# Will this change to a Trainium2 kernel pass its check?

The kernel runs 3 model parts in a row (bertl, mixerl, mpt1b) on the 8 cores of one Trainium2 chip. It is written with Tile and Bass and kept as a source tree under src/, which a build step joins into one file. The check builds it, runs it in the instruction-level simulator with the race detector on, and compares the outputs with a reference. The source before the change passes.

## The change

~~~diff
--- a/src/bertl/outproj.py
+++ b/src/bertl/outproj.py
@@ -26,7 +26,7 @@
         m = s.dve.mark(nc.vector.tensor_tensor(out=a[sn][:rows, c], in0=a.pairs[pair][:rows, n, :], in1=a["xb" + g][:, c], op=ALU.add))
         marks.append(norms.half_stats(k, a[f"ln{i}"], n, a[sn][:rows, c], m))
     k.free[2 * pair] = k.free[2 * pair + 1] = m
-    mean, r, m = norms.rstd(k, a[f"ln{i}"], rows, EPS, *marks)
+    mean, r, _, m = norms.moments(k, a[f"ln{i}"], rows, EPS, *marks)
     marks = []
     for n in range(2):
         c = slice(n * 512, (n + 1) * 512)
--- a/src/bertl/secondnorm.py
+++ b/src/bertl/secondnorm.py
@@ -25,7 +25,7 @@
             m = s.dve.mark(nc.vector.tensor_tensor(out=x, in0=a.pairs[SUMS][:rows, n, :], in1=x, op=ALU.add))
             marks.append(norms.half_stats(k, ln, n, x, m))
         s.ends(m, a.pairs[SUMS])
-        mean, r, m = norms.rstd(k, ln, rows, EPS, *marks)
-        m = norms.affine(k, s.dve, y0[:], a[tn][:rows], a[sn][:rows], mean, r, a["r_gm"][:rows], a["r_bm"][:rows], m)
+        mean, r, m, p = norms.moments(k, ln, rows, EPS, *marks)
+        m = norms.affine(k, s.dve, y0[:], a[tn][:rows], a[sn][:rows], mean, r, a["r_gm"][:rows], a["r_bm"][:rows], m, p)
         s.ends(m, ln, a[tn], a[sn], y0, a["r_gm"], a["r_bm"])
 
--- a/src/common/consts.py
+++ b/src/common/consts.py
@@ -13,6 +13,7 @@
         s.ends(s.pool.mark(nc.gpsimd.memset(a["bv"][:], 0.0)), a["bv"])
         s.ends(s.dve.mark(nc.vector.memset(a["ones"][:], 1.0)), a["ones"])
         s.ends(s.dve.mark(nc.vector.memset(a["v"][:], 1.0)), a["v"])
+        s.ends(s.dve.mark(nc.vector.memset(a["power"][:], -0.5)), a["power"])
 def other_heads(k):
     nc, a, m = k.nc, k.a, None
     with Section(k, "other_heads") as s:
--- a/src/common/norms.py
+++ b/src/common/norms.py
@@ -1,28 +1,22 @@
-from src.common.ctx import ALU, I32
-GUESS = float(0x5F3759DF - (1 << 22))
-STEPS = (-1.50088, -1.5000006)
+from src.common.ctx import ALU
 def half_stats(k, ln, h, src, *after):
     s = k.s
     s.dve.wait(*after)
     return s.dve.mark(k.nc.vector.bn_stats(out=ln[: src.shape[0], 6 * h : 6 * h + 6], in_=src))
-def rstd(k, ln, rows, eps, *after):
-    s, v = k.s, k.nc.vector
-    mean, var, half, t, y = (ln[:rows, i : i + 1] for i in range(12, 17))
+def moments(k, ln, rows, eps, *after):
+    s = k.s
+    mean, var, v, r = (ln[:rows, i : i + 1] for i in (12, 13, 14, 16))
     s.dve.wait(*after)
-    s.dve.wait(s.dve.mark(v.bn_aggr(out=ln[:rows, 12:14], in_=ln[:rows, 0:12].rearrange("p (c s) -> p c s", s=6))))
-    s.dve.wait(s.dve.mark(v.tensor_scalar(out=half, in0=var, scalar1=0.5, scalar2=eps / 2, op0=ALU.mult, op1=ALU.add)))
-    m = s.dve.mark(v.tensor_scalar(out=y.bitcast(I32), in0=half.bitcast(I32), scalar1=-0.5, scalar2=GUESS, op0=ALU.mult, op1=ALU.add))
-    for step in STEPS:
-        s.dve.wait(m)
-        s.dve.wait(s.dve.mark(v.tensor_scalar(out=t, in0=y, scalar1=y, scalar2=half, op0=ALU.mult, op1=ALU.mult)))
-        m = s.dve.mark(v.scalar_tensor_tensor(out=y, in0=t, scalar=step, in1=y, op0=ALU.add, op1=ALU.mult))
-    return mean, y, m
+    m = s.dve.mark(k.nc.vector.bn_aggr(out=ln[:rows, 12:14], in_=ln[:rows, 0:12].rearrange("p (c s) -> p c s", s=6)))
+    s.pool.wait(m)
+    s.pool.wait(s.pool.mark(k.nc.gpsimd.tensor_scalar(out=v, in0=var, scalar1=eps, scalar2=None, op0=ALU.add)))
+    return mean, r, m, s.pool.mark(k.nc.gpsimd.tensor_tensor(out=r, in0=v, in1=k.a["power"][:rows], op=ALU.pow))
 def center(k, line, out, src, mean, r, *after):
     line.wait(*after)
     return line.mark(line.eng.tensor_scalar(out=out, in0=src, scalar1=mean, scalar2=r, op0=ALU.subtract, op1=ALU.mult))
-def affine(k, line, out, t, src, mean, r, gain, bias, *after):
-    line.wait(*after)
+def affine(k, line, out, t, src, mean, r, gain, bias, m=None, p=None):
+    line.wait(m)
     m = line.mark(line.eng.scalar_tensor_tensor(out=t, in0=src, scalar=mean, in1=gain, op0=ALU.subtract, op1=ALU.mult))
-    line.wait(m)
+    line.wait(m, p)
     return line.mark(line.eng.scalar_tensor_tensor(out=out, in0=t, scalar=r, in1=bias, op0=ALU.mult, op1=ALU.add))
 
--- a/src/common/plan.py
+++ b/src/common/plan.py
@@ -12,6 +12,7 @@
 }
 for _i, (_n, _w) in enumerate((("rows_of", 8), ("rows_tile", 1), ("rows_index", 1))):
     PLAN[_n] = (512 + 32 * _i, (128, _w), I32, 0, 0)
+PLAN["power"] = (640, (128, 1), F32, 0, 5)
 for _i in range(8):
     PLAN[f"ln{_i}"] = (3616 + 96 * _i, (128, 24), F32, 0, 5)
 
--- a/src/mixerl/channelnorm.py
+++ b/src/mixerl/channelnorm.py
@@ -12,7 +12,7 @@
             c = slice(n * 512, (n + 1) * 512)
             m = s.dve.mark(nc.vector.tensor_tensor(out=a["x1m"][:, c], in0=a["ot"][:, c], in1=a["y0A"][:, c], op=ALU.add))
             marks.append(norms.half_stats(k, ln, n, a["x1m"][:, c], m))
-        mean, r, m = norms.rstd(k, ln, 96, EPS, *marks)
+        mean, r, _, m = norms.moments(k, ln, 96, EPS, *marks)
         for n in range(2):
             c = slice(n * 512, (n + 1) * 512)
             m = norms.center(k, s.dve, a["n1"][:, c], a["x1m"][:, c], mean, r, m)
--- a/src/mixerl/tokennorm.py
+++ b/src/mixerl/tokennorm.py
@@ -1,17 +1,13 @@
 from src.common import norms
-from src.common.ctx import ALU
 from src.common.section import Section
 from src.mixerl.config import EPS
 def norm(k):
-    a, v = k.a, k.nc.vector
+    a = k.a
     x, ln = a["y0A"], a["ln4"]
     with Section(k, "token_norm") as s:
         marks = [norms.half_stats(k, ln, n, x[:, n * 512 : (n + 1) * 512]) for n in range(2)]
-        mean, r, m = norms.rstd(k, ln, 96, EPS, *marks)
-        m = norms.center(k, s.dve, a["h"][:], x[:], mean, r, m)
-        for row, op in (("r_gt", ALU.mult), ("r_bt", ALU.add)):
-            s.dve.wait(m)
-            m = s.dve.mark(v.tensor_tensor(out=a["h"][:], in0=a["h"][:], in1=a[row][:], op=op))
+        mean, r, m, p = norms.moments(k, ln, 96, EPS, *marks)
+        m = norms.affine(k, s.dve, a["h"][:], a["t"][:96], x[:], mean, r, a["r_gt"][:], a["r_bt"][:], m, p)
         s.makes(m, a["h"])
-        s.ends(m, x, ln, a["r_gt"], a["r_bt"])
+        s.ends(m, x, ln, a["t"], a["r_gt"], a["r_bt"])
 
--- a/src/mpt1b/norm.py
+++ b/src/mpt1b/norm.py
@@ -5,7 +5,7 @@
     a, s = k.a, k.s
     x, ln = a["y1"], a["ln6"]
     marks = [norms.half_stats(k, ln, n, x[:64, n * 512 : (n + 1) * 512], made[n]) for n in range(2)]
-    mean, r, m = norms.rstd(k, ln, 64, EPS, *marks)
+    mean, r, _, m = norms.moments(k, ln, 64, EPS, *marks)
     m = norms.center(k, s.dve, a["pn"][:64], x[:64], mean, r, m)
     s.ends(m, ln, a["pn"])
     return m
~~~

## Review

The diff adds tile "power" at offset 640 in src/common/plan.py with phases 0 to 5, and new GPSIMD work in norms.moments. Which other tiles in src/common/plan.py lie near byte 640?

~~~text
$ cat -n src/common/plan.py | sed -n '1,70p'
1	from src.common.ctx import BF, F32, I32
2	PLAN = {
3	    "ident": (0, (128, 128), BF, 0, 5),
4	    "ones": (256, (128, 128), BF, 0, 5),
5	    "selA": (1024, (128, 6, 96), BF, 0, 5),
6	    "selB": (2176, (128, 4, 64), BF, 0, 5),
7	    "s16": (2688, (128, 16), BF, 0, 5),
8	    "vecs0": (2816, (22, 128), BF, 0, 0),
9	    "vecs1": (3072, (46, 128), BF, 0, 2),
10	    "cols0": (3328, (128, 22), F32, 0, 3),
11	    "cols1": (3424, (128, 46), F32, 0, 5),
12	}
13	for _i, (_n, _w) in enumerate((("rows_of", 8), ("rows_tile", 1), ("rows_index", 1))):
14	    PLAN[_n] = (512 + 32 * _i, (128, _w), I32, 0, 0)
15	for _i in range(8):
16	    PLAN[f"ln{_i}"] = (3616 + 96 * _i, (128, 24), F32, 0, 5)
~~~

The diff puts "power" at 640 to 644, above rows_index at 576 and below selA at 1024, so no clash inside this file; the meaning of the last two numbers is not shown. Which lines read PLAN, and where are tiles placed or registered, and who else names "power" or moments?

~~~text
$ grep -rnE 'PLAN|power|phase|tensor_free|alloc|tile_pool|rstd|"cols1"|norms\.|"consts"|consts\.' src
src/mpt1b/norm.py:7:    marks = [norms.half_stats(k, ln, n, x[:64, n * 512 : (n + 1) * 512], made[n]) for n in range(2)]
src/mpt1b/norm.py:8:    mean, r, m = norms.rstd(k, ln, 64, EPS, *marks)
src/mpt1b/norm.py:9:    m = norms.center(k, s.dve, a["pn"][:64], x[:64], mean, r, m)
src/mpt1b/plan.py:2:PLAN = {
src/mpt1b/plan.py:12:    PLAN[f"pwd{_i}"] = (_at, (128, 8, 512), BF, 4, 5)
src/mpt1b/plan.py:14:    PLAN[f"pwu{_i}"] = (150016 + 16384 * _i, (128, 16, 512), BF, 2, 5)
src/mpt1b/plan.py:16:    PLAN[f"prp{_i}"] = (100864 + 1024 * _i, (128, 512), BF, 5, 5)
src/mpt1b/plan.py:17:    PLAN[f"ppart{_i}"] = (109056 + 1024 * _i, (128, 512), BF, 5, 5)
src/mpt1b/plan.py:18:    PLAN[f"y2_{_i}"] = (67584 + 1024 * _i, (16, 512), BF, 5, 5)
src/mpt1b/fold.py:8:    g0, g1 = (a["cols1"][:, COL["g_m"] + j : COL["g_m"] + j + 1] for j in (f, f + 8))
src/mpt1b/fold.py:13:        s.ends(m, w, tmp, a["cols1"])
src/bertl/secondnorm.py:26:            marks.append(norms.half_stats(k, ln, n, x, m))
src/bertl/secondnorm.py:28:        mean, r, m = norms.rstd(k, ln, rows, EPS, *marks)
src/bertl/secondnorm.py:29:        m = norms.affine(k, s.dve, y0[:], a[tn][:rows], a[sn][:rows], mean, r, a["r_gm"][:rows], a["r_bm"][:rows], m)
src/bertl/plan.py:2:PLAN = {
src/bertl/plan.py:47:    PLAN["r_" + _n] = (67584 + 2048 * _i, (96, 1024), BF, 0, 4 if _n in ("gm", "bm") else 2)
src/bertl/plan.py:49:    PLAN[f"p{_i}"] = (109056 + 2048 * _i, (128, 2, 512), BF, 1, 1)
src/bertl/plan.py:50:PLAN["ls"] = (117248, (128, 512), F32, 1, 1)
src/bertl/plan.py:51:PLAN["rec"] = (119296, (128, 512), F32, 1, 1)
src/bertl/plan.py:53:    PLAN[f"x{_j}"] = (109056 + 2048 * _j, (128, 1024), BF, 0, 0)
src/bertl/plan.py:55:    PLAN[f"part{_j}"] = (109056 + 2048 * _j, (128, 1024), BF, 2, 3)
src/bertl/plan.py:56:    PLAN[f"rp{_j}"] = (121344 + 2048 * _j, (128, 1024), BF, 1, 3)
src/bertl/plan.py:58:    PLAN[f"part{6 + _j}"] = (43008 + 2048 * _j, (128, 1024), BF, 3, 4)
src/bertl/plan.py:59:    PLAN[f"rp{6 + _j}"] = (100864 + 2048 * _j, (128, 1024), BF, 4, 4)
src/bertl/outproj.py:27:        marks.append(norms.half_stats(k, a[f"ln{i}"], n, a[sn][:rows, c], m))
src/bertl/outproj.py:29:    mean, r, m = norms.rstd(k, a[f"ln{i}"], rows, EPS, *marks)
src/bertl/outproj.py:33:        marks.append(norms.center(k, s.dve, a["nrm" + g][:, c], a[sn][:rows, c], mean, r, m))
src/bertl/residual.py:18:        m = norms.affine(k, s.dve, x, t, x, mean, r, a["r_ga"][:rows], a["r_bab"][:rows])
src/schedule.py:25:    k.a = Arena(tc.nc, plan_of([plan.PLAN, bertl_plan.PLAN, mixerl_plan.PLAN, mpt1b_plan.PLAN]))
src/schedule.py:32:        consts.matrices(k)
src/schedule.py:34:        consts.other_heads(k)
src/schedule.py:46:    cols, col = ("cols0", bertl.COL["b_up"]) if layer == "bertl" else ("cols1", mixerl.COL["b_c0up"])
src/schedule.py:83:                consts.columns(k, "vecs1", "cols1", 6)
src/schedule.py:84:                consts.selectors(k)
src/common/section.py:20:        self.sets = [{n: tc.alloc_semaphore(f"{n}_{i}") for n in names} for i in range(3)]
src/common/arena.py:25:            assert last < first2 or last2 < first, f"{name} [{lo}, {hi}) and {name2} [{lo2}, {hi2}) share bytes in one phase"
src/common/arena.py:30:        self.pairs = [nc.alloc_psum_tensor(f"pair{i}", [128, 2, 512], F32) for i in range(4)]
src/common/arena.py:34:            self.placed[name] = self.nc.alloc_sbuf_tensor_at(name, list(shape), dt, offset=BASE + off)
src/common/stream.py:5:        self.rings = {n: [k.tc.alloc_semaphore(f"load{n}_{i}") for i in range(n)] for n in (HEAD, DRIP)}
src/common/stream.py:7:        self.soft = k.tc.alloc_semaphore("load_soft")
(61 lines in all)
~~~

The last grep pointed to src/schedule.py:25, where the plans are joined, to src/common/arena.py:25, which asserts against shared bytes, and to section.py:20 for semaphores. Which order do the sections in src/schedule.py follow, and where does token_norm stand?

~~~text
$ cat -n src/schedule.py | sed -n '18,97p'
18	from src.mpt1b import config as mpt1b
19	from src.mpt1b import finish as mpt1b_finish
20	from src.mpt1b import fold, norm
21	from src.mpt1b import loads as mpt1b_loads
22	from src.mpt1b import plan as mpt1b_plan
23	def run(tc, ins, outs):
24	    k = Ctx(tc, ins, outs)
25	    k.a = Arena(tc.nc, plan_of([plan.PLAN, bertl_plan.PLAN, mixerl_plan.PLAN, mpt1b_plan.PLAN]))
26	    k.sems, k.stream = Sems(tc), stream.Stream(k)
27	    k.every = [tc.nc.dram_tensor(f"every{i}", list(o.shape), BF) for i, o in enumerate(outs)]
28	    with tc.manual_schedule():
29	        tc.nc.scalar.preload_act_table_set("natural_log_exp_and_others")
30	        bertl_loads.head(k)
31	        rows.table(k)
32	        consts.matrices(k)
33	        bertl_loads.value_bias(k)
34	        consts.other_heads(k)
35	        bertl_loads.own_rows(k)
36	        bertl_loads.rest(k)
37	        bertl_loads.vectors(k, "vecs1", mixerl.VECS)
38	        mixerl_loads.weights(k)
39	        k.pid = tc.nc.sync.partition_id()
40	        first_link(k)
41	        second_link(k)
42	        third_link(k)
43	        fourth_link(k)
44	def up(k, w, x, hid, m, layer):
45	    k.stream.drip()
46	    cols, col = ("cols0", bertl.COL["b_up"]) if layer == "bertl" else ("cols1", mixerl.COL["b_c0up"])
47	    mlp.up(k, k.a[w], k.a[x], k.a[hid], m, k.a[cols], col)
48	def down(k, w, hid, j, part):
49	    k.stream.drip()
50	    mlp.down(k, k.a[w], k.a[hid], j, k.a[part])
51	def send_part(k, link, dst, src):
52	    link.scatter(k.a[dst][:], k.a[src][:], "R (S q) n -> S (R q) n", S=8)
53	def first_link(k):
54	    a = k.a
55	    with Link(k, "attention", 4, [a[n][:] for n in ("recvA", "recvB", "allxA0", "allxA1")]) as link:
56	        group_a(k)
57	        link.scatter(a["recvA"][:], a["mixA"][:], "R p S t -> S p R t")
58	        warm(k, 8, 3)
59	        outproj.project_a(k)
60	        group_b(k, lambda k: outproj.flip(k, "A"))
61	        first = link.gather(a["allxA0"][:], a["x1TA"][:, 0], "R p k t -> S p R k t", hold=None)
62	        link.scatter(a["recvB"][:], a["mixB"][:], "R p S t -> S p R t")
63	        k.nc.scalar.preload_act_table_set("gelu_apprx_tanh_and_others")
64	        residual.keep(k, "A")
65	        warm(k, 12, 0)
66	        link.landed(first)
67	        link.gather(a["allxA1"][:], a["x1TA"][:, 1], "R p k t -> S p R k t", hold=True)
68	        for m in range(3):
69	            up(k, "wu", "allxA0", "hidA0", m, "bertl")
70	        outproj.project_b(k)
71	        up(k, "wu", "allxA0", "hidA0", 3, "bertl")
72	def second_link(k):
73	    a = k.a
74	    outs = [a[n][:] for n in ("allxB", *(f"rp{j}" for j in range(6)), "ht", "ot")]
75	    with Link(k, "tokens", 10, [*outs, k.every[0][0:768, :]]) as link:
76	        mpt1b_loads.up(k)
77	        for j in range(6):
78	            for m in range(2 * j, 2 * j + 2) if j < 2 else ():
79	                up(k, "wu", "allxA1", "hidA1", m, "bertl")
80	            if j == 1:
81	                outproj.flip_b(k)
82	                link.gather(a["allxB"][:], a["x1TB"][:], "R p k t -> S p R k t")
83	                consts.columns(k, "vecs1", "cols1", 6)
84	                consts.selectors(k)
85	                residual.keep(k, "B")
86	            down(k, "wd", f"hidA{j // 3}", j % 3, f"part{j}")
87	            send_part(k, link, f"rp{j}", f"part{j}")
88	        up(k, "wu", "allxB", "hidB", 0, "bertl")
89	        for tiles in ([0, 1, 2, 3], [4], [5]):
90	            secondnorm.add_up(k, "A", tiles)
91	        secondnorm.second_norm(k, "A")
92	        tokennorm.norm(k)
93	        link.scatter(a["ht"][:], a["h"][:], "R (j q) (S c) -> S (R q) j c", S=8, q=16)
94	        for m in range(1, 4):
95	            up(k, "wu", "allxB", "hidB", m, "bertl")
96	        warm(k, 4, 0)
97	        for j in (6, 7):
~~~

The last grep pointed to semaphores allocated in three sets at src/common/section.py:20. How do mark, wait, makes and ends work in src/common/section.py, and which engines' increments share a semaphore?

~~~text
$ cat -n src/common/section.py | sed -n '1,80p'
1	class Line:
2	    def __init__(self, section, eng, sem):
3	        self.section, self.eng, self.sem, self.n, self.seen = section, eng, sem, 0, {}
4	    def mark(self, inst):
5	        inst.then_inc(self.sem, 1)
6	        self.n += 1
7	        return self, self.n
8	    def wait(self, *marks):
9	        for m in marks:
10	            if isinstance(m, list):
11	                self.wait(*m)
12	            elif m is not None and m[0].section is self.section and self.seen.get(m[0], 0) < m[1]:
13	                self.eng.wait_ge(m[0].sem, m[1])
14	                self.seen[m[0]] = m[1]
15	    def last(self):
16	        return (self, self.n) if self.n else None
17	class Sems:
18	    def __init__(self, tc):
19	        names = ("pe", "act", "dve", "pool")
20	        self.sets = [{n: tc.alloc_semaphore(f"{n}_{i}") for n in names} for i in range(3)]
21	        self.turn = 0
22	    def take(self):
23	        self.turn += 1
24	        return self.sets[self.turn % len(self.sets)]
25	class Section:
26	    def __init__(self, k, name):
27	        self.k, self.name = k, name
28	    def __enter__(self):
29	        nc, sems = self.k.nc, self.k.sems.take()
30	        self.pe = Line(self, nc.tensor, sems["pe"])
31	        self.act = Line(self, nc.scalar, sems["act"])
32	        self.dve = Line(self, nc.vector, sems["dve"])
33	        self.pool = Line(self, nc.gpsimd, sems["pool"])
34	        self.done, self.sole, self.rest = {}, set(), []
35	        self.k.s = self
36	        self.guard = self.k.tc.tile_critical(name=self.name, done=self.done)
37	        self.guard.__enter__()
38	        return self
39	    def ends(self, mark, *tensors):
40	        if mark[0].section is self:
41	            self.rest.append((mark, tensors))
42	    def makes(self, mark, *tensors):
43	        self.sole.add((mark[0], mark[1]))
44	        self._list(mark, tensors)
45	    def _list(self, mark, tensors):
46	        self.done.setdefault((mark[0].sem, mark[1]), []).extend(t[:] for t in tensors)
47	    def __exit__(self, *exc):
48	        if exc[0] is None:
49	            for (line, n), tensors in self.rest:
50	                if (line, n) in self.sole:
51	                    if (line, line.n) in self.sole:
52	                        line.wait(line.last())
53	                        line.mark(line.eng.nop())
54	                    n = line.n
55	                self._list((line, n), tensors)
56	            for line in (self.pe, self.act, self.dve, self.pool):
57	                if line.n:
58	                    self.done.setdefault((line.sem, line.n), [])
59	        return self.guard.__exit__(*exc)
~~~

Line.wait skips marks of other sections, and done lists the tensors given to makes, and to ends with a mark of the same section, while the moments users never list "power". src/schedule.py:57, 61, 62, 66, 67, 87 and 93 use Link scatter, gather with hold and landed, between sections that now carry GPSIMD work. GPSIMD order could block: how are those links issued and waited for in src/common/exchange.py?

~~~text
$ cat -n src/common/exchange.py | sed -n '1,75p'
1	from src.common import layout
2	class Link:
3	    def __init__(self, k, name, sends, outs):
4	        self.k, self.name, self.n = k, name, 0
5	        self.guard = k.tc.collective(replica_groups=layout.GROUPS, shared_outs=outs, sems=sends)
6	    def __enter__(self):
7	        self.cc = self.guard.__enter__()
8	        self.k.link = self
9	        return self
10	    def __exit__(self, *exc):
11	        assert exc[0] or self.n == len(self.cc.sems), (self.name, self.n)
12	        return self.guard.__exit__(*exc)
13	    def take(self):
14	        self.n += 1
15	        return self.cc.sems[self.n - 1]
16	    def _send(self, out, in_, hold, **word):
17	        sem = self.take()
18	        inc = self.cc.remote_dma_broadcast_einops(out, in_, remote_sem=sem, **word)
19	        if hold is not None:
20	            self.cc.wait_inc(sem, inc, acquire=[out], block_collective=hold)
21	        return sem, inc, out
22	    def landed(self, send):
23	        sem, inc, out = send
24	        self.cc.wait_inc(sem, inc, acquire=[out], block_collective=True)
25	    def scatter(self, out, in_, pattern, hold=False, **sizes):
26	        return self._send(out, in_, hold, rearrange=pattern, sizes=sizes or None)
27	    def gather(self, out, in_, pattern, hold=False, **sizes):
28	        return self._send(out, in_, hold, repeat=pattern, sizes=sizes or None)
~~~

The section lines show that semaphore sets rotate over three sections and that line order is per engine. The diff changes the marks in src/bertl/outproj.py and drops one of them. Which sections call the changed norm in outproj, do they already use s.pool, and which tiles do they end?

~~~text
$ cat -n src/bertl/outproj.py | sed -n '1,80p'
1	from src.bertl.config import COL, EPS, GROUPS, ROWS
2	from src.bertl.scores import rows
3	from src.common import norms
4	from src.common.ctx import ALU
5	from src.common.flip import flip_rows
6	from src.common.section import Section
7	def _project(k, g, between=lambda: None):
8	    nc, a, s = k.nc, k.a, k.s
9	    rows, pair, marks = GROUPS[g][1], ROWS[g][3], []
10	    for n in range(2):
11	        between() if n else None
12	        bank = a.pairs[pair][:rows, n, :]
13	        for r in range(8):
14	            mm = nc.tensor.matmul(bank, lhsT=a["recv" + g][:, r, :], rhs=a["wo"][:, r, n * 512 : (n + 1) * 512], start=r == 0, stop=r == 7)
15	        marks.append(s.pe.mark(mm))
16	    s.ends(marks[1], a["recv" + g], a["wo"])
17	    return marks
18	def _norm(k, g, made):
19	    nc, a, s = k.nc, k.a, k.s
20	    rows = GROUPS[g][1]
21	    sn, _, i, pair = ROWS[g]
22	    marks = []
23	    for n in range(2):
24	        c = slice(n * 512, (n + 1) * 512)
25	        s.dve.wait(made[n])
26	        m = s.dve.mark(nc.vector.tensor_tensor(out=a[sn][:rows, c], in0=a.pairs[pair][:rows, n, :], in1=a["xb" + g][:, c], op=ALU.add))
27	        marks.append(norms.half_stats(k, a[f"ln{i}"], n, a[sn][:rows, c], m))
28	    k.free[2 * pair] = k.free[2 * pair + 1] = m
29	    mean, r, m = norms.rstd(k, a[f"ln{i}"], rows, EPS, *marks)
30	    marks = []
31	    for n in range(2):
32	        c = slice(n * 512, (n + 1) * 512)
33	        marks.append(norms.center(k, s.dve, a["nrm" + g][:, c], a[sn][:rows, c], mean, r, m))
34	    s.ends(marks[1], a["xb" + g], a[sn], a[f"ln{i}"])
35	    return marks
36	def flip(k, g):
37	    a, s = k.a, k.s
38	    rows, pair = GROUPS[g][1], ROWS[g][3]
39	    x1T = a["x1T" + g]
40	    out = (lambda f: x1T[:, :, f, :]) if g == "A" else (lambda f: x1T[:, f, :])
41	    for m in flip_rows(k, a["nrm" + g][:], rows, pair, [(slice(0, rows), out)], a["cols0"], COL["g_a"], COL["b_a"])[0]:
42	        s.makes(m, x1T)
43	        s.ends(m, a.pairs[pair], a["cols0"])
44	    s.ends(s.pe.last(), a["nrm" + g], a["ident"])
45	def project_a(k):
46	    a = k.a
47	    with Section(k, "project_a") as s:
48	        made = _project(k, "A", lambda: rows(k, bank=2))
49	        s.ends(k.free[2], a["q0"], a["q1"], a.pairs[1])
50	        s.ends(s.pe.last(), a["nm"], a["ident"])
51	        m = _norm(k, "A", made)[1]
52	        s.ends(m, a["nrmA"], a.pairs[ROWS["A"][3]])
53	def project_b(k):
54	    a = k.a
55	    with Section(k, "project_b") as s:
56	        m = _norm(k, "B", _project(k, "B"))[1]
57	        s.ends(m, a["nrmB"], a.pairs[ROWS["B"][3]])
58	def flip_b(k):
59	    with Section(k, "flip_b"):
60	        flip(k, "B")
~~~

The schedule shows the order of links; the diff now uses a["t"] with 96 rows in token_norm, whose phase range was not shown, and reads "r_gt" and "r_bt" there. Where is "t" placed, who uses it, and which lines use gpsimd or s.pool?

~~~text
$ grep -rnE '"t"|"t[AB]?"|tn\b|gpsimd|pool\.|\.placed|"r_g|"ln|ln\{|tile_critical|67584|"y0' src
src/mpt1b/norm.py:6:    x, ln = a["y1"], a["ln6"]
src/mpt1b/plan.py:18:    PLAN[f"y2_{_i}"] = (67584 + 1024 * _i, (16, 512), BF, 5, 5)
src/bertl/secondnorm.py:19:    sn, tn, i, _ = ROWS[g]
src/bertl/secondnorm.py:20:    ln, y0 = a[f"ln{2 + i}"], a["y0" + g]
src/bertl/secondnorm.py:29:        m = norms.affine(k, s.dve, y0[:], a[tn][:rows], a[sn][:rows], mean, r, a["r_gm"][:rows], a["r_bm"][:rows], m)
src/bertl/secondnorm.py:30:        s.ends(m, ln, a[tn], a[sn], y0, a["r_gm"], a["r_bm"])
src/bertl/config.py:7:ROWS = {"A": ("s", "t", 0, 3), "B": ("s2", "t2", 1, 2)}
src/bertl/plan.py:12:    "y0B": (86016, (64, 1024), BF, 4, 5),
src/bertl/plan.py:19:    "t": (137728, (128, 1024), F32, 1, 3),
src/bertl/plan.py:44:    "y0A": (209408, (96, 1024), BF, 2, 4),
src/bertl/plan.py:47:    PLAN["r_" + _n] = (67584 + 2048 * _i, (96, 1024), BF, 0, 4 if _n in ("gm", "bm") else 2)
src/bertl/outproj.py:27:        marks.append(norms.half_stats(k, a[f"ln{i}"], n, a[sn][:rows, c], m))
src/bertl/outproj.py:29:    mean, r, m = norms.rstd(k, a[f"ln{i}"], rows, EPS, *marks)
src/bertl/outproj.py:34:    s.ends(marks[1], a["xb" + g], a[sn], a[f"ln{i}"])
src/bertl/loads.py:22:    k.stream.load(k.a["bv"], [(k.a["bv"][0:1, :], k.ins["bertl_b_v"][:].unsqueeze(0))], k.nc.gpsimd)
src/bertl/residual.py:14:    sn, tn, i, _ = ROWS[g]
src/bertl/residual.py:15:    mean, r = a[f"ln{i}"][:rows, 12:13], a[f"ln{i}"][:rows, 16:17]
src/bertl/residual.py:16:    x, t = a[sn][:rows], a[tn][:rows]
src/bertl/residual.py:18:        m = norms.affine(k, s.dve, x, t, x, mean, r, a["r_ga"][:rows], a["r_bab"][:rows])
src/bertl/residual.py:19:        s.ends(m, a[sn], a[tn], a[f"ln{i}"], a["r_ga"], a["r_bab"])
src/schedule.py:107:        rows_out(k, link, 0, 0, 6, a["y0A"][:])
src/schedule.py:114:            link.gather(a[f"alln{c}"][:], a[f"n1T{c}"][:], "R p k t -> S p R k t", hold=True)
src/schedule.py:123:                up(k, "cwu", f"alln{name[0]}", f"mhid{name[0]}", name[1], "mixerl")
src/schedule.py:159:                rows_out(k, link, 0, 6, 10, a["y0B"][:])
src/common/section.py:33:        self.pool = Line(self, nc.gpsimd, sems["pool"])
src/common/section.py:36:        self.guard = self.k.tc.tile_critical(name=self.name, done=self.done)
src/common/arena.py:29:        self.nc, self.plan, self.placed = nc, plan, {}
src/common/arena.py:32:        if name not in self.placed:
src/common/arena.py:34:            self.placed[name] = self.nc.alloc_sbuf_tensor_at(name, list(shape), dt, offset=BASE + off)
src/common/arena.py:35:        return self.placed[name]
src/common/home.py:16:                k.nc.gpsimd.dma_start(out=out, in_=in_)
src/common/stream.py:18:        sem = self.soft if queue is k.nc.gpsimd else self.rings[self.ring][self._next(self.ring)[0]]
src/common/stream.py:20:        with k.tc.tile_critical(name=f"load{self.n}", done={(sem, 16 * len(parts)): [tensor[:]]}):
src/common/stream.py:25:        with self.k.tc.tile_critical(name=f"load{self.n}", done={(self.soft, 16): [t[:] for t in tensors]}):
src/common/stream.py:36:        with k.tc.tile_critical(name=f"load{self.n}", done=done):
src/common/stream.py:54:            with k.tc.tile_critical(name=f"load{self.n}", done={(sem, 16): [tensor[:]]}):
src/common/rows.py:9:        m = s.pool.mark(nc.gpsimd.iota(of[:], pattern=[[Q, CORES]], base=0, channel_multiplier=1))
src/common/rows.py:17:    pid = nc.gpsimd.partition_id()
src/common/rows.py:19:        s.ends(s.pool.mark(nc.gpsimd.tensor_copy(out=a["rows_index"][:], in_=a["rows_of"][:, bass.ds(pid, 1)])), a["rows_of"], a["rows_index"])
src/common/rows.py:22:        k.stream.indirect([tensor, a["rows_index"]], lambda: nc.gpsimd.indirect_dma_start(
(57 lines in all)
~~~

"t" lies at 137728 in phases 1 to 3 and src/common/exchange.py:20 and 24 call wait_inc with block_collective, but no engine is shown. Open: what GPSIMD work may stand among the sends, and how an undeclared "power" read is ordered. Which lines of the libraries define collective, wait_inc, block_collective and tile_critical?

~~~text
$ grep -rnE 'block_collective|def collective|def wait_inc|def tile_critical|remote_sem|shared_outs' lib/concourse
(library or docs, not printed)
~~~

The grep did not show the Tile collective itself, but pointed to lib/concourse/open_sends.py at line 656, a message about wait_inc with block_collective and GPSIMD waits. Hazard: new pool instructions while a send is open. What does open_sends.py refuse near that line, and does ordinary GPSIMD compute count?

~~~text
$ cat -n lib/concourse/open_sends.py | sed -n '595,672p'
(library or docs, not printed)
~~~

The lines build a refusal message for a reset of the descriptor rings at a point where a send counting on its own local_sem may still be reading them, because some path lacks a GPSIMD wait on that send's count; they did not show ordinary GPSIMD compute as a counted step. Open is whether pool work in channel_norm or the mpt norm can stand ahead of a send it needs. From src/schedule.py:93, what order do the later sends and norm sections have?

~~~text
$ cat -n src/schedule.py | sed -n '96,162p'
96	        warm(k, 4, 0)
97	        for j in (6, 7):
98	            down(k, "wd", "hidB", j - 6, f"part{j}")
99	        warm(k, 7, 0)
100	        tokenmix.up(k)
101	        tokenmix.down(k)
102	        link.scatter(a["ot"][:], a["o2"][:], "R (S q) j c -> S (j q) (R c)", hold=True, S=8, q=16)
103	        for j in (8, 9):
104	            down(k, "wd", "hidB", j - 6, f"part{j}")
105	        warm(k, 10, 0)
106	        channelnorm.norm(k)
107	        rows_out(k, link, 0, 0, 6, a["y0A"][:])
108	def third_link(k):
109	    a = k.a
110	    outs = ("alln0", "alln1", *(f"mrp{j}" for j in range(6)), *(f"rp{j}" for j in range(6, 10)), "palln")
111	    with Link(k, "channels", 13, [a[n][:] for n in outs]) as link:
112	        channelnorm.flip(k)
113	        for c in range(2):
114	            link.gather(a[f"alln{c}"][:], a[f"n1T{c}"][:], "R p k t -> S p R k t", hold=True)
115	        channelnorm.keep(k)
116	        warm(k, 28, 0)
117	        for j in range(6, 10):
118	            send_part(k, link, f"rp{j}", f"part{j}")
119	        mpt1b_loads.down(k)
120	        folds, copies = iter(range(16)), iter(range(6))
121	        def unit(name, n_folds):
122	            if isinstance(name, tuple):
123	                up(k, "cwu", f"alln{name[0]}", f"mhid{name[0]}", name[1], "mixerl")
124	            else:
125	                down(k, "cwd", f"mhid{name // 4}", name % 4, f"mpart{name}")
126	                if name < 4:
127	                    send_part(k, link, f"mrp{name}", f"mpart{name}")
128	            for j in islice(copies, 1):
129	                copy_out(k, 0, j)
130	            for _ in range(n_folds):
131	                fold.fold(k, next(folds))
132	        for m in range(4):
133	            unit((0, m), 2)
134	        unit((1, 0), 1)
135	        for j in range(4):
136	            unit(j, 1)
137	        for m in range(1, 4):
138	            unit((1, m), 1)
139	        secondnorm.add_up(k, "B", [6, 7, 8, 9])
140	        finish.finish(k, 0, lambda made: norm.norm(k, made))
141	        unit(4, 0)
142	        unit(5, 0)
143	        norm.flip(k)
144	        link.gather(a["palln"][:], a["pnT"][:], "R p k t -> S p R k t", hold=True)
145	        for j in (4, 5):
146	            send_part(k, link, f"mrp{j}", f"mpart{j}")
147	        mpt1b_finish.odd_rows(k)
148	        warm(k, 8, 0)
149	def fourth_link(k):
150	    a = k.a
151	    every = [k.every[0][768:1280, :], k.every[1][:, :], k.every[2][:, :]]
152	    secondnorm.second_norm(k, "B")
153	    with Link(k, "mpt", 18, [a[f"prp{i}"][:] for i in range(8)] + every) as link:
154	        for m in range(8):
155	            k.stream.drip()
156	            mlp.up(k, a[f"pwu{m // 4}"], a["palln"], a["phid"], m, None, 0, wm=m % 4)
157	            if m == 3:
158	                finish.finish(k, 1)
159	                rows_out(k, link, 0, 6, 10, a["y0B"][:])
160	                rows_out(k, link, 1, 0, 6, a["y1"][:])
161	        copies = iter([*((0, j) for j in range(6, 10)), *((1, j) for j in range(6))])
162	        for i, (g, n) in enumerate(mpt1b.PIECES):
~~~

The schedule lines shown so far leave the bytes open: Arena asserts where tiles share bytes in one phase, and "power" takes 640 to 644 in phases 0 to 5 while "t" is used in token_norm. Which entries of the plan files and which arena lines decide both?

~~~text
$ grep -rnE ': \(|PLAN\[|assert|BASE|with Section|for _\w+(, _\w+)? in|vector.memset' src
src/mpt1b/norm.py:7:    marks = [norms.half_stats(k, ln, n, x[:64, n * 512 : (n + 1) * 512], made[n]) for n in range(2)]
src/mpt1b/norm.py:14:    with Section(k, "mpt_flip") as s:
src/mpt1b/norm.py:19:                mm = nc.tensor.matmul(bank[:, n * 64 : (n + 1) * 64], lhsT=a["pn"][:64, f : f + 128], rhs=a["ident"][:64, :64], start=True, stop=True)
src/mpt1b/plan.py:3:    "odd": (6144, (16, 2, 1024), BF, 4, 5),
src/mpt1b/plan.py:4:    "palln": (127488, (128, 8, 8, 32), BF, 4, 5),
src/mpt1b/plan.py:5:    "fold0": (137728, (128, 512), F32, 4, 4),
src/mpt1b/plan.py:6:    "fold1": (139776, (128, 512), F32, 4, 4),
src/mpt1b/plan.py:7:    "phid": (96768, (128, 8, 2, 128), BF, 5, 5),
src/mpt1b/plan.py:8:    "pn": (117248, (96, 1024), BF, 5, 5),
src/mpt1b/plan.py:9:    "pnT": (119296, (128, 8, 32), BF, 5, 5),
src/mpt1b/plan.py:11:for _i, _at in enumerate((187904, 196096, 51200, 59392)):
src/mpt1b/plan.py:12:    PLAN[f"pwd{_i}"] = (_at, (128, 8, 512), BF, 4, 5)
src/mpt1b/plan.py:13:for _i in range(2):
src/mpt1b/plan.py:14:    PLAN[f"pwu{_i}"] = (150016 + 16384 * _i, (128, 16, 512), BF, 2, 5)
src/mpt1b/plan.py:15:for _i in range(8):
src/mpt1b/plan.py:16:    PLAN[f"prp{_i}"] = (100864 + 1024 * _i, (128, 512), BF, 5, 5)
src/mpt1b/plan.py:17:    PLAN[f"ppart{_i}"] = (109056 + 1024 * _i, (128, 512), BF, 5, 5)
src/mpt1b/plan.py:18:    PLAN[f"y2_{_i}"] = (67584 + 1024 * _i, (16, 512), BF, 5, 5)
src/mpt1b/fold.py:9:    with Section(k, f"fold{i}") as s:
src/mpt1b/finish.py:6:    with Section(k, "odd_rows") as s:
src/mpt1b/finish.py:20:    with Section(k, f"finish_p{i}") as s:
src/bertl/secondnorm.py:8:    with Section(k, "add_up" + g) as s:
src/bertl/secondnorm.py:12:                rhs = a[f"rp{j}"][:, n * 512 : (n + 1) * 512]
src/bertl/secondnorm.py:21:    with Section(k, "second_norm" + g) as s:
src/bertl/secondnorm.py:24:            x = a[sn][:rows, n * 512 : (n + 1) * 512]
src/bertl/config.py:3:GROUPS = {"A": (range(6), 96), "B": (range(6, 10), 64)}
src/bertl/config.py:7:ROWS = {"A": ("s", "t", 0, 3), "B": ("s2", "t2", 1, 2)}
src/bertl/inproj.py:14:            mm = nc.tensor.matmul(bank[:, n * 128 : (n + 1) * 128], lhsT=x[:, f::8], rhs=a["ident"][:], start=True, stop=True)
src/bertl/inproj.py:57:            lhsT = a[f"xT{b}"][:, f, (t0 + t) * 128 : (t0 + t + 1) * 128]
src/bertl/inproj.py:58:            out = bank[:, t * 128 : (t + 1) * 128]
src/bertl/plan.py:3:    "part": (4384, (128, 10, 2, 2), F32, 0, 1),
src/bertl/plan.py:4:    "bv": (4544, (128, 128), BF, 0, 0),
src/bertl/plan.py:5:    "neg": (4800, (128, 10, 2), F32, 0, 0),
src/bertl/plan.py:6:    "wo": (34816, (128, 8, 1024), BF, 0, 2),
src/bertl/plan.py:7:    "hidB": (38912, (128, 4, 4, 128), BF, 3, 3),
src/bertl/plan.py:8:    "wu": (51200, (128, 8, 512), BF, 0, 3),
src/bertl/plan.py:9:    "wd": (59392, (128, 4, 1024), BF, 0, 3),
src/bertl/plan.py:10:    "recvA": (86016, (128, 8, 96), BF, 0, 1),
src/bertl/plan.py:11:    "recvB": (87552, (128, 8, 64), BF, 0, 2),
src/bertl/plan.py:12:    "y0B": (86016, (64, 1024), BF, 4, 5),
(173 lines in all)
~~~

Open beside the bytes: Section passes a name and done, but no list of reads, to tile_critical at src/common/section.py:36, so the undeclared read of "power" and the new "pool" counts depend on the library. Which lines in the stub explain done, dependencies and semaphores of a critical?

~~~text
$ grep -rnE '[Cc]ritical.*(read|wait|depend|done|semaphore|engine|clear|reset)|done.*(semaphore|tensor|release)' lib/concourse/tile_rust.pyi
(library or docs, not printed)
~~~

The last look in the stub printed one comment line, 673, on waiting for a tile_critical without done; it did not show how undeclared reads are ordered. The schedule showed each norm section placed before the sends that use its result. Does the check accept the GPSIMD work among the links, with the library's side left open?

## Verdict

1. The change computes the reciprocal root on GPSIMD through ALU.pow instead of on DVE, adds the constant "power", and makes token_norm write "t".
2. Order inside a section: before, DVE waited on its own marks. Now GPSIMD waits for the bn_aggr mark, then for its own add, and center, or affine where it is given p, waits for the pow mark before reading r; the affine of src/bertl/residual.py:18 is given no mark and reads r in a later section. The DVE mark that ends ln follows that wait, and section.py:56-58 lists the pool count as well.
3. Bytes: "power" takes 640 to 644; rows_index starts at 576 and selA at 1024 in src/common/plan.py. "t" at 137728 spans phases 1 to 3 and fold0 there is phase 4; arena.py:25 asserts when bytes are shared in one phase. The mixerl plan was not read, so this stays partly open. token_norm ends "t".
4. The read of "power" is in no ends list. Its memset is listed in consts; how Tile orders the undeclared read was not seen. Open, likely harmless because the memset is early and final.
5. Heaviest risk: GPSIMD order against the links. The recvA scatter stands ahead of project_a (schedule.py:57-59), the gather of allxA0 after it, recvB's scatter and the blocking allxA1 gather ahead of project_b (62-70), and ot's scatter ahead of channel_norm (102-106). Each section needs sends already issued on every core, so no cycle appears. This is likely, not closed.
6. Likely outcome: passes.

Forecast: passes.

## The check

~~~text
tile_stack_bertl_mixerl_mpt1b.py: 41 modules, 1363 lines
Relative error of output 0 in the simulator: 3.098e-03
Relative error of output 1 in the simulator: 4.518e-03
Relative error of output 2 in the simulator: 5.270e-03
1 passed
~~~

## What the pass rests on

The run answered the last question: the changed kernel passed, with relative errors 3.098e-03, 4.518e-03 and 5.270e-03. The diff of src/common/norms.py shows that affine, where it is given p, takes r from GPSIMD and joins it to DVE at the second wait. Does the check notice when that wait keeps m but loses p?

In affine of src/common/norms.py, line.wait(m, p) is what makes DVE wait for the GPSIMD pow that writes r, column 16 of the ln tile, before the second scalar_tensor_tensor reads r. The wait for m covers DVE's own first operation. Without p, second_norm and token_norm read r while nothing orders the read after the pow, because the two engines join nowhere else between them. The failure should be a data race on an ln tile; a read of bytes not yet written is possible instead if DVE gets there first.

~~~diff
--- a/src/common/norms.py
+++ b/src/common/norms.py
@@ -17,6 +17,6 @@
 def affine(k, line, out, t, src, mean, r, gain, bias, m=None, p=None):
     line.wait(m)
     m = line.mark(line.eng.scalar_tensor_tensor(out=t, in0=src, scalar=mean, in1=gain, op0=ALU.subtract, op1=ALU.mult))
-    line.wait(m, p)
+    line.wait(m)
     return line.mark(line.eng.scalar_tensor_tensor(out=out, in0=t, scalar=r, in1=bias, op0=ALU.mult, op1=ALU.add))
 
~~~

The build should succeed and the simulator run should stop with a RaceCondition from the race detector, between the GPSIMD tensor_tensor pow and the DVE scalar_tensor_tensor on an ln tile, likely in second_norm of group A.

~~~text
tile_stack_bertl_mixerl_mpt1b.py: 41 modules, 1363 lines
E   concourse.bass_interp.WorkerRaceCondition: Worker process crashed during simulation: 1 (exit code 1), 2 (exit code 1), 3 (exit code 1), 4 (exit code 1), 5 (exit code 1), 6 (exit code 1), 7 (exit code 1), 8 (exit code 1)
E   Worker 1 raised bass_rust.RaceCondition: Single-core race (core 0)
E   READ(timed_kernel/ln2_1677) without proper synchronization with prior op WRITE(timed_kernel/ln2_1677) which is Pool instruction #25, but this READ is only synchronized with Pool instructions through #23.
E   Prior Instruction I-1692 :  PL TensorTensor wait:S[Pool_sequencer_88]>=3 out=[dt.float32@timed_kernel/ln2_1677_set+16:[[24, 96], [1, 1]]] in=[dt.float32@timed_kernel/ln2_1677_set+14:[[24, 96], [1, 1]], dt.float32@timed_kernel/power_197_set:[[1, 96], [1, 1]]] op=AluOpType.pow  update:S[pool_1]++1 layer=timed_kernel
E   Current Instruction I-1696 : DVE TensorScalarPtr wait:S[load12_11]>=48 out=[dt.bfloat16@timed_kernel/y0A_1678_set:[[1024, 96], [1, 1024]]] in=[dt.float32@timed_kernel/t_1195_set:[[1024, 96], [1, 1024]], dt.float32@timed_kernel/ln2_1677_set+16:[[24, 96], [1, 1]], dt.bfloat16@timed_kernel/r_bm_316_set:[[1024, 96], [1, 1024]]] op0=AluOpType.mult reverse0=False op1=AluOpType.add reverse1=False apply_transpose=False is_tensor_scalar_addr=False is_scalar_tensor_tensor=True is_tensor_tensor_scan=False negate_second_output=False  update:S[dve_1]++1 layer=timed_kernel
E   Prior WRITE AP: PhysicalAccessPattern(ap=[[24, 96], [1, 1]], offset=16, dtype=dt.float32, dynamic_ap_info=None, memref='timed_kernel/ln2_1677', memsetref='timed_kernel/ln2_1677_set', shape_register=None, bass_ap=None)
E   Current READ AP: PhysicalAccessPattern(ap=[[24, 96], [1, 1]], offset=16, dtype=dt.float32, dynamic_ap_info=None, memref='timed_kernel/ln2_1677', memsetref='timed_kernel/ln2_1677_set', shape_register=None, bass_ap=None)
E   Shadow view of prior WRITE:1055
E   Shadow view of current READ:1055
E   Prior Instruction Traceback:
E     File "test_sim_stack_bertl_mixerl_mpt1b.py", line 1161, in test_tile_stack_bertl_mixerl_mpt1b
E       _rtest()
E     File "test_sim_stack_bertl_mixerl_mpt1b.py", line 867, in test_tile_stack_bertl_mixerl_mpt1b
E       _ret = tile_stack_bertl_mixerl_mpt1b_kernel(tc, ins, outs)
E     File "src/main.py:6, in tile_stack_bertl_mixerl_mpt1b_kernel
E       schedule__run(tc, ins, outs)
E     File "src/schedule.py:41, in schedule__run
E       schedule__second_link(k)
E     File "src/schedule.py:91, in schedule__second_link
E       bertl_secondnorm__second_norm(k, "A")
E     File "src/bertl/secondnorm.py:28, in bertl_secondnorm__second_norm
E       mean, r, m, p = common_norms__moments(k, ln, rows, bertl_config__EPS, *marks)
E     File "src/common/norms.py:13, in common_norms__moments
E       return mean, r, m, s.pool.mark(k.nc.gpsimd.tensor_tensor(out=r, in0=v, in1=k.a["power"][:rows], op=common_ctx__ALU.pow))
E   Current Instruction Traceback:
E     File "test_sim_stack_bertl_mixerl_mpt1b.py", line 1161, in test_tile_stack_bertl_mixerl_mpt1b
E       _rtest()
E     File "test_sim_stack_bertl_mixerl_mpt1b.py", line 867, in test_tile_stack_bertl_mixerl_mpt1b
E       _ret = tile_stack_bertl_mixerl_mpt1b_kernel(tc, ins, outs)
E     File "src/main.py:6, in tile_stack_bertl_mixerl_mpt1b_kernel
E       schedule__run(tc, ins, outs)
E     File "src/schedule.py:41, in schedule__run
E       schedule__second_link(k)
E     File "src/schedule.py:91, in schedule__second_link
E       bertl_secondnorm__second_norm(k, "A")
E     File "src/bertl/secondnorm.py:29, in bertl_secondnorm__second_norm
E       m = common_norms__affine(k, s.dve, y0[:], a[tn][:rows], a[sn][:rows], mean, r, a["r_gm"][:rows], a["r_bm"][:rows], m, p)
E     File "src/common/norms.py:21, in common_norms__affine
E       return line.mark(line.eng.scalar_tensor_tensor(out=out, in0=t, scalar=r, in1=bias, op0=common_ctx__ALU.mult, op1=common_ctx__ALU.add))
E   caused by RuntimeError: in instruction I-1696: OpDebugInfo(OpDebugInfoData { op_name: None, tensorizer_id: None, filename: Some("tile_stack_bertl_mixerl_mpt1b.py"), lineno: Some(257), bass_funcname: Some("common_norms__affine"), kernel_name: Some("test_tile_stack_bertl_mixerl_mpt1b:timed_kernel"), 
E   (The other workers' errors are in this exception's `raised`, and on stderr.)
1 failed
~~~

## Why

In src/common/norms.py, moments writes r, column 16 of an ln tile, on GPSIMD with pow. In second_norm and token_norm, affine reads it on DVE after line.wait(m, p), where p is the pow's mark. The changed kernel passed; without p in that wait, worker 1 raised a RaceCondition on ln2 in second_norm of group A, between the Pool pow and the DVE read. The order of the "power" read after its memset and the GPSIMD work among the links were not tried separately. In these runs, the kernel held where each DVE read of r's column, in the section that computed it, came after a wait on the mark of the latest write before it, and failed where GPSIMD made that write and affine's wait left its mark out.

Read before the verdict: src/common/plan.py:1-70, src/schedule.py:18-97, src/common/section.py:1-80, src/common/exchange.py:1-75, src/bertl/outproj.py:1-80, lib/concourse/open_sends.py:595-672, src/schedule.py:96-162.
